# Will this change to a Trainium2 kernel pass its check?

The kernel runs 3 model parts in a row (tinystar, lstm, stablelm) on the 8 cores of one Trainium2 chip. It is written with Tile and Bass and kept as a source tree under src/, which a build step joins into one file. The check builds it, runs it in the instruction-level simulator with the race detector on, and compares the outputs with a reference. The source before the change passes.

## The change

~~~diff
--- a/src/duet.py
+++ b/src/duet.py
@@ -98,13 +98,13 @@
             (self.drive(1, high), self.own_inputs, self.pump(2), self.drive(2, low), self.own_rows(0), self.first_rows(0), self.decode.prepare,
              self.turn(3)),
             (self.pump(3), self.drive(2, high), self.drive(3, low + high), self.warm(2, 7), self.turn(3)),
-            (self.pump(2), self.turned, self.fold(2), self.qkv(0), self.qkv(1), self.rotate, self.stored(y0[0])),
-            (self.own_columns, self.pump(2), self.queries, self.own_rows(2), self.scores(0), self.pump(1), self.new_scores, self.scores(1), self.rows(0),
+            (self.pump(2), self.turned, self.own_rows(2), self.fold(2), self.qkv(0), self.qkv(1), self.rotate, self.stored(y0[0])),
+            (self.own_columns, self.pump(2), self.queries, self.own_rows(3), self.scores(0), self.pump(1), self.new_scores, self.scores(1), self.rows(0),
              self.rows(1), self.weigh(0)),
             (self.pump(3), self.scores(2), self.scores(3), self.rows(2), self.spread(0), self.rows(3), self.weigh(2), self.mixed(0), self.weigh(3),
              self.spread(1), self.spread(2), self.stored(y0[1])),
             (self.pump(2), self.mixed(1), self.spread(3), self.mixed(2), self.qkv(2), self.taken(0), self.decode.new_share, self.mixed(3)),
-            (self.own_rows(3, 4, 5, 6), self.warm(4), pause, self.warm(2), pause, self.warm(2), self.stored(*y0[2:], y1[0])),
+            (self.own_rows(4, 5, 6), self.warm(4), pause, self.warm(2), pause, self.warm(2), self.stored(*y0[2:], *y1[:2])),
         )
     def sends(self):
         ls, sl, out = self.ls, self.sl, self.outputs
@@ -112,7 +112,8 @@
         store = lambda *ns: [lambda: out.store_tokens(*ns)]
         mixes = [lambda: self.exchange.gather(sl.mixall[:].rearrange("p r u b -> p r (u b)"), sl.mixt[:].rearrange("p u b -> p (u b)"))]
         ahead = {2: [lambda: self.exchange.gather(sl.x[:], ls.first[:])], 7: mixes}
-        behind = (first(0), first(1), [], first(2) + store(0), first(3, 0), store(1), [], store(2, 3) + [lambda: out.store_rows(0, act=True)])
+        behind = (first(0), first(1), [], first(2) + store(0), first(3, 0, 1), store(1), [],
+                  store(2, 3) + [lambda: out.store_rows(0, act=True), lambda: out.store_rows(1)])
         return [(ahead.get(n, []), b) for n, b in enumerate(behind)]
     def run(self, outputs):
         self.outputs = outputs
@@ -135,10 +136,9 @@
         output.run(lanes, arena, sl)
         with Section(lanes, "rows") as s:
             self.own_rows(7)(s)
-        rows = [outputs.rows(ls, *at) for at in ((1,), (2,), (3, 0), (3, 1))]
+        rows = [outputs.rows(ls, *at) for at in ((2,), (3, 0), (3, 1))]
         last = sl.y2all[:], sl.y2[:], lambda r: sl.y2all[:, r, :], range(8)
-        self.exchange.to_first(*rows[:3], last, rows[3], settle=ls.y0[:])
-        outputs.store_rows(1, act=True)
+        self.exchange.to_first(*rows[:2], last, rows[2], settle=ls.y0[:])
         outputs.store_last(sl.y2all)
         for at in ((2,), (3, 0), (3, 1)):
             outputs.store_rows(*at)
~~~

## Review

The diff moves own_rows(2) and own_rows(3) earlier, sends row group 1 inside the duet and drops outputs.rows(ls, 1) from the closing exchange. What do the units own_rows and stored of src/duet.py do?

~~~text
$ cat -n src/duet.py | sed -n '1,80p'
1	from src.common import norm
2	from src.common.order import Section
3	from src.common.types import Act
4	from src.common.warm import pause, warm
5	from src.lstm import cell, project, start, steps
6	from src.lstm.config import CELL, FORGET, IN, OUT
7	from src.stablelm import attend, heads, load, output
8	class Early:
9	    def __init__(self, lanes, arena, c, ls, sl, keys, ins, vectors):
10	        self.arena, self.c, self.ls, self.sl, self.keys, self.ins, self.lane = arena, c, ls, sl, keys, ins, vectors
11	    def vectors(self, s):
12	        load.small(s, self.ins, self.sl, self.lane)
13	    def columns(self, s):
14	        load.columns(s, self.arena, self.c, self.sl, 4)
15	    def hidden(self, s):
16	        self.keys.turn(s, 20)
17	    def wait(self, s):
18	        heads.shift(s, self.arena, self.c, self.sl, 0, 4)
19	        heads.fold(s, self.sl, 0)
20	    def hand_over(self, s, ready):
21	        start.turned(s, self.arena, self.c, self.ls, ready)
22	class Duet:
23	    def __init__(self, lanes, arena, c, ls, sl, keys, stream, exchange):
24	        self.lanes, self.arena, self.c, self.ls, self.sl, self.stream, self.exchange = lanes, arena, c, ls, sl, stream, exchange
25	        self.keys, self.decode, self.own = keys, attend.Decode(lanes.nc, arena, c, sl), lanes.dma()
26	    def turn(self, n):
27	        return lambda s: self.keys.turn(s, n)
28	    def pump(self, n, behind=False):
29	        def piece(s):
30	            if behind:
31	                s.sp.wait(s.dve, s.dve.n)
32	            self.stream.pump(s, n, 2)
33	        return piece
34	    def drive(self, i, quarters, step=(0, 1)):
35	        return lambda s: cell.drive(s, self.arena, self.ls, i, quarters, step)
36	    def second_drive(self, s):
37	        self.drive(0, range(4), (1,))(s)
38	    def fold(self, n):
39	        return lambda s: heads.fold(s, self.sl, n)
40	    def warm(self, n, bank=5):
41	        def piece(s):
42	            warm(s, self.arena, bank, self.c.ident[:], self.ls.w_back[:, 0, :], n)
43	            s.done(s.pe, self.c.ident)
44	        return piece
45	    def stored(self, *tensors):
46	        return lambda s: s.hold(s.dve, s.stated + 1, *tensors)
47	    def own_inputs(self, s):
48	        project.own_columns(s, self.c, self.ls, s.dve)
49	    def own_rows(self, *steps):
50	        def piece(s):
51	            for i, n in enumerate(steps):
52	                project.rows(s, self.arena, self.c, self.ls, n, 7 - i % 2, s.dve if i % 2 else s.act)
53	        return piece
54	    def first_rows(self, n):
55	        return lambda s: project.first_rows(s, self.arena, self.ls, n, 6)
56	    def own_columns(self, s):
57	        load.own_input(s, self.c, self.sl, self.own)
58	    def qkv(self, part):
59	        return lambda s: heads.project(s, self.arena, self.c, self.sl, part)
60	    def rotate(self, s):
61	        heads.rotate(s, self.sl)
62	    def queries(self, s):
63	        heads.spread(s, self.arena, self.c, self.sl, self.decode)
64	    def new_scores(self, s):
65	        heads.new_scores(s, self.arena, self.sl)
66	    def scores(self, g):
67	        return lambda s: self.decode.scores(s, g)
68	    def rows(self, *groups):
69	        return lambda s: self.decode.rows(s, *groups)
70	    def weigh(self, g):
71	        return lambda s: self.decode.weigh(s, g)
72	    def largest(self, g):
73	        return lambda s: self.decode.largest(s, g)
74	    def powers(self, g):
75	        return lambda s: self.decode.powers(s, g)
76	    def spread(self, g):
77	        return lambda s: self.decode.spread(s, g)
78	    def mixed(self, g):
79	        return lambda s: self.decode.mix(s, g)
80	    def taken(self, half):
~~~

Lines 49-53 show that own_rows takes bank 7 with s.act for the first step of each call, then bank 6 with s.dve. The first 80 lines stop before the section table. What do the whole tables, sends and run of src/duet.py show about the order of the moved units and gathers?

~~~text
$ cat -n src/duet.py | sed -n '80,148p'
80	    def taken(self, half):
81	        def piece(s):
82	            self.decode.take(s, 2 * half)
83	            self.decode.take(s, 2 * half + 1)
84	        return piece
85	    def total(self, half):
86	        return lambda s: self.decode.total(s, half)
87	    def turned_mix(self, half):
88	        return lambda s: self.decode.turn(s, half)
89	    def ahead(self):
90	        return {0: {FORGET: (self.warm(4),)}, 2: {FORGET: (self.own_rows(1),), IN: (self.first_rows(1),)}, 5: {FORGET: (self.largest(1),), CELL: (self.powers(1),)},
91	                7: {FORGET: (self.taken(1),), CELL: (self.total(0), self.total(1)), OUT: (self.turned_mix(0), self.turned_mix(1))}}
92	    def turned(self, s):
93	        heads.turned(s, self.arena, self.c, self.sl)
94	    def pieces(self):
95	        low, high, y0, y1 = (0, 1), (2, 3), list(self.outputs.y0.values()), self.outputs.y1
96	        return (
97	            (self.second_drive, self.pump(2), self.drive(1, low), self.turn(6)),
98	            (self.drive(1, high), self.own_inputs, self.pump(2), self.drive(2, low), self.own_rows(0), self.first_rows(0), self.decode.prepare,
99	             self.turn(3)),
100	            (self.pump(3), self.drive(2, high), self.drive(3, low + high), self.warm(2, 7), self.turn(3)),
101	            (self.pump(2), self.turned, self.fold(2), self.qkv(0), self.qkv(1), self.rotate, self.stored(y0[0])),
102	            (self.own_columns, self.pump(2), self.queries, self.own_rows(2), self.scores(0), self.pump(1), self.new_scores, self.scores(1), self.rows(0),
103	             self.rows(1), self.weigh(0)),
104	            (self.pump(3), self.scores(2), self.scores(3), self.rows(2), self.spread(0), self.rows(3), self.weigh(2), self.mixed(0), self.weigh(3),
105	             self.spread(1), self.spread(2), self.stored(y0[1])),
106	            (self.pump(2), self.mixed(1), self.spread(3), self.mixed(2), self.qkv(2), self.taken(0), self.decode.new_share, self.mixed(3)),
107	            (self.own_rows(3, 4, 5, 6), self.warm(4), pause, self.warm(2), pause, self.warm(2), self.stored(*y0[2:], y1[0])),
108	        )
109	    def sends(self):
110	        ls, sl, out = self.ls, self.sl, self.outputs
111	        first = lambda n, *rows: [lambda: self.exchange.to_first(*(out.rows(ls, i) for i in rows), kept=[out.tokens(ls, n)])]
112	        store = lambda *ns: [lambda: out.store_tokens(*ns)]
113	        mixes = [lambda: self.exchange.gather(sl.mixall[:].rearrange("p r u b -> p r (u b)"), sl.mixt[:].rearrange("p u b -> p (u b)"))]
114	        ahead = {2: [lambda: self.exchange.gather(sl.x[:], ls.first[:])], 7: mixes}
115	        behind = (first(0), first(1), [], first(2) + store(0), first(3, 0), store(1), [], store(2, 3) + [lambda: out.store_rows(0, act=True)])
116	        return [(ahead.get(n, []), b) for n, b in enumerate(behind)]
117	    def run(self, outputs):
118	        self.outputs = outputs
119	        lanes, arena, c, ls, sl, ahead = self.lanes, self.arena, self.c, self.ls, self.sl, self.ahead()
120	        start.send_inputs(ls, self.exchange)
121	        with Section(lanes, "start_state") as s:
122	            start.start_state(s, arena, c, ls)
123	            for n in (1, 2):
124	                heads.shift(s, arena, c, sl, n, 1 + n)
125	            c.table(s, Act.Exp)
126	            heads.fold(s, sl, 1)
127	        for n, (pieces, sends) in enumerate(zip(self.pieces(), self.sends())):
128	            steps.run(lanes, arena, c, ls, n, self.stream, self.exchange, pieces, sends, ahead.get(n, {}))
129	            if n == 2:
130	                with Section(lanes, "statistics") as s:
131	                    heads.statistics(s, sl)
132	                norm.power(lanes, c, sl, self.exchange.cc.last_trigger)
133	                with Section(lanes, "centre") as s:
134	                    heads.centre(s, sl)
135	        output.run(lanes, arena, sl)
136	        with Section(lanes, "rows") as s:
137	            self.own_rows(7)(s)
138	        rows = [outputs.rows(ls, *at) for at in ((1,), (2,), (3, 0), (3, 1))]
139	        last = sl.y2all[:], sl.y2[:], lambda r: sl.y2all[:, r, :], range(8)
140	        self.exchange.to_first(*rows[:3], last, rows[3], settle=ls.y0[:])
141	        outputs.store_rows(1, act=True)
142	        outputs.store_last(sl.y2all)
143	        for at in ((2,), (3, 0), (3, 1)):
144	            outputs.store_rows(*at)
~~~

Lines 101-107 show own_rows(2) in step 4 and own_rows(3, 4, 5, 6) in step 7; the diff moves own_rows(2) to step 3 and own_rows(3) to step 4, and the gather of rows 1 from line 140 to step 4. Where are to_first, rows, store_rows, settle, kept, y1 and the row tiles defined and used in src/?

~~~text
$ grep -rnE 'to_first|def rows|store_rows|settle|kept|\by1|\.y0\b|rowall|store_tokens|def tokens|def first_rows|all_rows' src
src/duet.py:54:    def first_rows(self, n):
src/duet.py:68:    def rows(self, *groups):
src/duet.py:95:        low, high, y0, y1 = (0, 1), (2, 3), list(self.outputs.y0.values()), self.outputs.y1
src/duet.py:107:            (self.own_rows(3, 4, 5, 6), self.warm(4), pause, self.warm(2), pause, self.warm(2), self.stored(*y0[2:], y1[0])),
src/duet.py:111:        first = lambda n, *rows: [lambda: self.exchange.to_first(*(out.rows(ls, i) for i in rows), kept=[out.tokens(ls, n)])]
src/duet.py:112:        store = lambda *ns: [lambda: out.store_tokens(*ns)]
src/duet.py:115:        behind = (first(0), first(1), [], first(2) + store(0), first(3, 0), store(1), [], store(2, 3) + [lambda: out.store_rows(0, act=True)])
src/duet.py:140:        self.exchange.to_first(*rows[:3], last, rows[3], settle=ls.y0[:])
src/duet.py:141:        outputs.store_rows(1, act=True)
src/duet.py:144:            outputs.store_rows(*at)
src/outputs.py:8:        self.y0 = {cores: nc.dram_tensor(f"y0all{cores[0]}", [P, len(cores), D], BF16) for cores in TOKENS}
src/outputs.py:9:        self.y1 = [nc.dram_tensor(f"y1all{i}", [SEQS, 2, 8 * P], BF16) for i in range(STEPS // 2)]
src/outputs.py:11:        return [t[:, :, :] for t in (*self.y0.values(), *self.y1)]
src/outputs.py:12:    def tokens(self, ls, n):
src/outputs.py:14:        return self.y0[cores][:, :, :], ls.y0[:], lambda r: self.y0[cores][:, r - cores[0], :], cores
src/outputs.py:15:    def rows(self, ls, i, t=None):
src/outputs.py:17:            return self.y1[i][:, :, :], ls.y1[i][:], lambda r: self.y1[i][:, :, r * P:(r + 1) * P], range(8)
src/outputs.py:18:        return self.y1[i][:, t, :], ls.y1[i + t][:, 0, :], lambda r: self.y1[i][:, t, r * P:(r + 1) * P], range(8)
src/outputs.py:19:    def store_tokens(self, *ns):
src/outputs.py:23:            self.nc.sync.dma_start(out=rows, in_=self.y0[cores][:, :, :], max_dma_last_dim=512, cond=self.pid < 1)
src/outputs.py:24:    def store_rows(self, i, *steps, act=False):
src/outputs.py:28:            (self.nc.scalar if act else self.nc.sync).dma_start(out=rows, in_=self.y1[i][:, t, :].rearrange("(r b) n -> b r n", r=8), cond=self.pid < 1)
src/tinystar/start.py:11:def rows_beyond(s, p):
src/tinystar/attend.py:27:    def rows(self, j):
src/tinystar/attend.py:109:    def settle(self, g):
src/tinystar/attend.py:152:            (1, 0): both(2, 1), (1, 1): both(2, 2), (1, 2): (lambda: a.settle(0), *both(2, 0)), (1, 3): base(2, 3),
src/tinystar/attend.py:153:            (1, 4): base(2, 0, 1, 2), (2, 2): (lambda: a.settle(1),)}
src/tinystar/attend.py:177:        a.settle(GROUPS - 1)
src/schedule.py:49:        tinystar.run(lanes, arena, c, ts, stream, exchange, ins, vectors, ls.y0, Early(lanes, arena, c, ls, sl, keys, ins, vectors[1]))
src/common/exchange.py:33:    def to_first(self, *sends, kept=(), settle=None):
src/common/exchange.py:34:        sends = (*kept, *sends)
src/common/exchange.py:43:                    own = self.own if any(mine is other[1] for other in kept) else None
src/common/exchange.py:48:            if settle is not None:
src/common/exchange.py:49:                self.cc.wait_inc(self.own, peer.peer_dma_mask.bit_count(), acquire_for_writing=[settle], block_collective=True)
src/lstm/start.py:10:        k = moves.turn(s, c, ps, [p.y0[:, f * P:(f + 1) * P] for f in range(first, first + n)])
src/lstm/start.py:16:        s.done(lane, p.y0)
src/lstm/start.py:17:    s.done(s.pe, p.y0, c.ident, arena.pairs[3])
src/lstm/project.py:17:def rows(s, arena, c, p, n, bank, lane):
src/lstm/project.py:18:    nc, (y1, t) = s.lanes.nc, p.rows(n)
src/lstm/project.py:26:    k = moves.copy_after(s, lane, y1[:, t, :], ps, (s.pe, k))
(49 lines in all)
~~~

The grep places to_first at line 33 of src/common/exchange.py, with kept and the settle wait on self.own at lines 43-49, and the copy into y1 at line 26 of src/lstm/project.py. Which slots, semaphores, counts and waits does to_first use?

~~~text
$ cat -n src/common/exchange.py | sed -n '1,60p'
1	from concourse import mybir
2	from concourse.replica_groups import get_cc_xor_peer_info
3	from src.common.types import CORES, GROUPS
4	NODE = 128
5	class Exchange:
6	    def __init__(self, tc, sems, buffers):
7	        self.tc, self.used, self.shared = tc, 0, {}
8	        self.open = tc.collective(replica_groups=GROUPS, shared_outs=buffers, sems=sems)
9	    def __enter__(self):
10	        self.cc = self.open.__enter__()
11	        self.own = self.cc.sems[-1]
12	        return self
13	    def __exit__(self, *args):
14	        if args[0] is None:
15	            assert self.used + 1 == len(self.cc.sems), f"{self.used} sends"
16	        return self.open.__exit__(*args)
17	    def gather(self, every, mine, pattern="R p f -> S p R f", hold=False, share=None):
18	        if share is None or share not in self.shared:
19	            self.shared[share] = self.cc.sems[self.used]
20	            self.used += 1
21	        sem = self.shared[share]
22	        inc = self.cc.remote_dma_broadcast_einops(every, mine, remote_sem=sem, repeat=pattern)
23	        self.cc.wait_inc(sem, inc, acquire=[every], block_collective=hold)
24	    def to_peer(self, *sends):
25	        sems = self.cc.sems[self.used:self.used + len(sends)]
26	        self.used += len(sends)
27	        for arm in self.tc.SwitchCoreId([mybir.EngineType.Pool], n=NODE):
28	            peer = get_cc_xor_peer_info(arm.logical, 2)
29	            for sem, (other, mine) in zip(sems, sends):
30	                self.cc.remote_dma(other, mine, remote_sem=sem, pid=peer.peer_pid, routing_id=peer.peer_routing_id, dma_engine_mask=peer.peer_dma_mask)
31	        for sem, (other, _) in zip(sems, sends):
32	            self.cc.wait_inc(sem, get_cc_xor_peer_info(0, 2).peer_dma_mask.bit_count(), acquire=[other])
33	    def to_first(self, *sends, kept=(), settle=None):
34	        sends = (*kept, *sends)
35	        sems = self.cc.sems[self.used:self.used + len(sends)]
36	        self.used += len(sends)
37	        peers = [get_cc_xor_peer_info(r, r) for r in range(CORES)]
38	        for arm in self.tc.SwitchCoreId([mybir.EngineType.Pool], n=NODE):
39	            r = arm.logical % CORES
40	            peer = get_cc_xor_peer_info(arm.logical, r)
41	            for sem, (every, mine, slot, cores) in zip(sems, sends):
42	                if r in cores:
43	                    own = self.own if any(mine is other[1] for other in kept) else None
44	                    self.cc.remote_dma(slot(r), mine, remote_sem=sem, pid=peer.peer_pid, routing_id=peer.peer_routing_id,
45	                                       dma_engine_mask=peer.peer_dma_mask, local_sem=own)
46	                if r == 0:
47	                    self.cc.wait_inc(sem, sum(peers[q].peer_dma_mask.bit_count() for q in cores), acquire=[every])
48	            if settle is not None:
49	                self.cc.wait_inc(self.own, peer.peer_dma_mask.bit_count(), acquire_for_writing=[settle], block_collective=True)
~~~

The same grep places the writer of the y1 row tiles at lines 17-26 of src/lstm/project.py. Which PSUM bank, which input tile and which waits do the moved own_rows(2) and own_rows(3) use there?

~~~text
$ cat -n src/lstm/project.py | sed -n '1,50p'
1	import concourse.bass as bass
2	from src.common import moves
3	from src.common.norm import beside, features
4	from src.common.types import P
5	from src.lstm.config import AHEAD, FT, KT, PER, SEQS
6	FIRST = (slice(0, SEQS), slice(SEQS, P))
7	def own_columns(s, c, p, lane):
8	    copy = s.lanes.nc.scalar.copy if lane is s.act else s.lanes.nc.vector.tensor_copy
9	    for i, n in enumerate(AHEAD):
10	        src = p.xt[i][:].rearrange("p r (n f b) -> p n f r b", f=FT, b=PER)[:, :, bass.ds(c.pid % FT, 1)]
11	        out = p.xown[:, i:i + n, :].rearrange("p n (f r b) -> p n f r b", f=1, r=8)
12	        lane.mark(copy(out, src))
13	    lane.mark(copy(p.natural[:].rearrange("p (b r) -> p r b", r=8), c.ident[0:SEQS, 0:SEQS].rearrange("p (r b) -> p r b", r=8)))
14	    s.give(p.xown.name, lane)
15	    s.hand(lane, p.xown, p.natural)
16	    s.done(lane, c.ident, *p.xt)
17	def rows(s, arena, c, p, n, bank, lane):
18	    nc, (y1, t) = s.lanes.nc, p.rows(n)
19	    ps = arena.bank(bank)[0:SEQS, 0:P]
20	    s.claim(s.pe, bank, p.xown.name)
21	    for k in range(KT):
22	        nc.tensor.matmul(ps, lhsT=p.state[n][:, k, :], rhs=p.w_own[:, k, :], start=k == 0, stop=False)
23	    nc.tensor.matmul(ps, lhsT=p.xown[:, n, :], rhs=c.ident[:], start=False, stop=False)
24	    k = s.pe.mark(nc.tensor.matmul(ps, lhsT=c.ones[:, 0:SEQS], rhs=p.b_out[:], start=False, stop=True))
25	    s.done(s.pe, p.w_own, p.state[n], p.xown, p.b_out, c.ident, c.ones, arena.pairs[bank // 2])
26	    k = moves.copy_after(s, lane, y1[:, t, :], ps, (s.pe, k))
27	    s.give(bank, lane, k)
28	    s.give(("rows", n), lane, k)
29	    s.hand(lane, y1)
30	    s.done(lane, arena.pairs[bank // 2])
31	def first_rows(s, arena, p, n, bank):
32	    nc, part = s.lanes.nc, FIRST[n]
33	    ps = arena.bank(bank)[part, 0:P]
34	    s.claim(s.pe, bank, ("rows", n))
35	    n = s.pe.mark(nc.tensor.matmul(ps, lhsT=p.natural[:, 0:part.stop - part.start], rhs=p.y1[0][:, n, :], start=True, stop=True))
36	    out = p.first[part, :]
37	    s.give(bank, s.dve, moves.copy_after(s, s.dve, features(out), ps, (s.pe, n)))
38	    s.dve.wait_self()
39	    s.dve.mark(nc.vector.bn_stats(beside(out), features(out)))
40	    s.hand(s.pe, p.y1[0])
41	    s.done(s.pe, p.natural, arena.pairs[bank // 2])
42	    s.hand(s.dve, p.first)
43	    s.done(s.dve, arena.pairs[bank // 2])
~~~

to_first, lines 33-49, takes a semaphore per entry and waits on core 0 for every entry; project.rows, lines 17-30, claims a bank, reads p.state[n] and hands y1 over. The table calls steps.run per step. In what order does src/lstm/steps.py place the state gather, the pieces, the Section end and the sends?

~~~text
$ cat -n src/lstm/steps.py | sed -n '1,60p'
1	from src.common.order import Section
2	from src.lstm import cell
3	def run(lanes, arena, c, p, n, stream, exchange, pieces, sends, ahead):
4	    i, t = divmod(n, 2)
5	    with Section(lanes, f"step{n}") as s:
6	        s.early(s.pe, arena.pairs[cell.PAIR[i]])
7	        s.early(s.act, p.gate, p.prod, arena.pairs[cell.PAIR[i]])
8	        s.early(s.dve, p.gate, p.prod, *p.cell, p.send[t])
9	        state = p.state[n - 1] if n else p.h0t
10	        if n == 0:
11	            for q in cell.ORDER:
12	                cell.back(s, arena, p, 0, 0, q, state)
13	        def add(q):
14	            for piece in ahead.get(q, ()):
15	                piece(s)
16	            if n == 0:
17	                cell.drive(s, arena, p, 0, (q,), (0,))
18	                return s.pe.n
19	            return s.pe.mark(cell.back(s, arena, p, i, t, q, state))
20	        cell.advance(s, arena, p, i, t, add)
21	        s.give(p.w_back.name, s.pe)
22	        s.done(s.pe, p.w_back, state, arena.pairs[cell.PAIR[i]])
23	        s.stated = s.dve.n - 1
24	        stream.behind(s, s.dve, s.stated)
25	        for piece in pieces:
26	            piece(s)
27	    for send in sends[0]:
28	        send()
29	    exchange.gather(p.state[n][:], p.send[t][:], share=("state", t))
30	    for send in sends[1]:
31	        send()
~~~

project.rows and first_rows rest on claim, give, hand and done of the Section imported from src/common/order.py; steps.py line 23 sets stated on it. How do these order bank reuse, the hand-over of y1[1] to the gather, and the stored hold on s.stated + 1?

~~~text
$ cat -n src/common/order.py | sed -n '1,80p'
1	class Lane:
2	    def __init__(self, engine, sem):
3	        self.engine, self.sem, self.n, self.seen = engine, sem, 0, {}
4	    def mark(self, inst, by=1):
5	        inst.then_inc(self.sem, by)
6	        self.n += by
7	        return self.n
8	    def wait(self, other, n):
9	        if n > self.seen.get(other, 0):
10	            self.engine.wait_ge(other.sem, n)
11	            self.seen[other] = n
12	    def wait_self(self):
13	        self.wait(self, self.n)
14	class Lanes:
15	    def __init__(self, tc, dmas):
16	        nc = tc.nc
17	        self.tc, self.nc = tc, nc
18	        self.spare = [tc.alloc_semaphore(f"dma{i}") for i in range(dmas)]
19	        self.pe = Lane(nc.tensor, tc.alloc_semaphore("lane_pe"))
20	        self.act = Lane(nc.scalar, tc.alloc_semaphore("lane_act"))
21	        self.dve = Lane(nc.vector, tc.alloc_semaphore("lane_dve"))
22	        self.pool = Lane(nc.gpsimd, tc.alloc_semaphore("lane_pool"))
23	        self.sp = Lane(nc.sync, None)
24	        self.dmas = []
25	    def dma(self):
26	        lane = Lane(None, self.spare.pop(0))
27	        self.dmas.append(lane)
28	        return lane
29	class Section:
30	    def __init__(self, lanes, name):
31	        self.lanes, self.name, self.keys, self.credits, self.arrivals = lanes, name, {}, {}, {}
32	        self.ends, self.hands, self.banks, self.started = {}, [], {}, []
33	        self.pe, self.act, self.dve, self.pool, self.sp = lanes.pe, lanes.act, lanes.dve, lanes.pool, lanes.sp
34	    def _all(self):
35	        return [self.pe, self.act, self.dve, self.pool, self.sp, *self.lanes.dmas]
36	    def __enter__(self):
37	        for lane in self._all():
38	            lane.n, lane.seen = 0, {}
39	        self.guard = self.lanes.tc.tile_critical(name=self.name, done=self.keys)
40	        self.guard.__enter__()
41	        return self
42	    def done(self, lane, *tensors):
43	        self.banks.update({(lane, t.name): (lane.n, t) for t in tensors if t.name.startswith("banks")})
44	        self.ends.setdefault(lane, {}).update((t.name, t) for t in tensors if not t.name.startswith("banks"))
45	    def hand(self, lane, *tensors, skip=0):
46	        self.hands.append((lane, lane.n + skip, tensors))
47	    def alone(self, c, lane, *tensors):
48	        self.hand(lane, *tensors)
49	        if lane is self.act:
50	            self.done(lane, c.spark, c.minus_half)
51	        lane.mark(lane.engine.copy(c.spark[:], c.minus_half[:]) if lane is self.act else lane.engine.engine_nop())
52	    def hold(self, lane, n, *tensors):
53	        self.hands.append((lane, n, tensors))
54	        self.early(self.sp, *tensors)
55	    def early(self, lane, *tensors):
56	        lane.engine.clobber_nop([lane.engine.lower_ap(t[:]) for t in tensors])
57	    def give(self, what, lane, n=None):
58	        self.credits.setdefault(what, []).append((lane, lane.n if n is None else n))
59	    def claim(self, lane, *what):
60	        for one in what:
61	            for other, n in self.credits.pop(one, ()):
62	                lane.wait(other, n)
63	    def arrived(self, lane, tensor):
64	        for dma, n in self.arrivals.get(tensor.name, ()):
65	            lane.wait(dma, n)
66	    def load(self, lane, out, in_, *tensors, engine=None, run=None):
67	        cap = {"max_dma_last_dim": run} if run else {}
68	        n = lane.mark((engine or self.lanes.nc.sync).dma_start(out=out, in_=in_, **cap), 16)
69	        if tensors:
70	            self.done(lane, *tensors)
71	        return n
72	    def __exit__(self, *args):
73	        if args[0] is None:
74	            for (lane, _), (n, bank) in self.banks.items():
75	                self.keys.setdefault((lane.sem, n), []).append(bank[:])
76	            for lane, n, tensors in self.hands:
77	                self.keys.setdefault((lane.sem, min(n, lane.n)), []).extend(t[:] for t in tensors)
78	            for lane in self._all():
79	                if lane.n:
80	                    self.keys.setdefault((lane.sem, lane.n), []).extend(t[:] for t in self.ends.get(lane, {}).values())
~~~

Lines 5-31 of steps.py show state n-1 read in step n and the gather of state n after it; order.py offers give and claim to order bank reuse in a section. Hazards: bank 7 in step 3 and 7, the act/dve order, the y1[1] bytes, the semaphore total. Which banks, gives and claims do turned, fold and project use in heads.py, called at src/duet.py lines 39-93?

~~~text
$ cat -n src/stablelm/heads.py | sed -n '1,78p'
1	from src.common import moves, norm
2	from src.common.types import Act, P, Alu, Axis
3	from src.stablelm.config import BATCH, E, EPS, GROUPS, HEADS, KT, OWN, PER, ROT
4	TURNED = (range(0, 5), range(5, 8))
5	def statistics(s, p):
6	    norm.finish_stats(s, p, EPS, p.x, norm.beside(p.x[:]))
7	def centre(s, p):
8	    out, x = p.xn[:].rearrange("p (r n) -> p r n", n=P), norm.features(p.x[:])
9	    ready = [norm.centre(s, out[:, 4 * h:4 * h + 4], x[:, 4 * h:4 * h + 4], p) for h in range(2)]
10	    s.done(s.dve, p.mv, p.rstd, p.xn, p.x)
11	    return max(ready)
12	def turned(s, arena, c, p):
13	    for h, lane in enumerate((s.dve, s.act)):
14	        tiles = TURNED[h]
15	        s.claim(s.pe, 6 + h)
16	        n = moves.turn(s, c, arena.bank16(6 + h), [p.xn[:, k * P:(k + 1) * P] for k in tiles])
17	        out = p.ht[:, tiles[0]:tiles[-1] + 1, :].rearrange("p k b -> p (k b)")
18	        moves.copy_after(s, lane, out, arena.bank16(6 + h)[:, 0:len(tiles) * P], (s.pe, n))
19	        s.give(6 + h, lane)
20	        s.give(("ht", h), lane)
21	        s.done(lane, p.ht, arena.pairs[3])
22	    s.done(s.pe, p.xn, c.ident, arena.pairs[3])
23	def shift(s, arena, c, p, n, bank):
24	    nc, w = s.lanes.nc, p.w[n]
25	    ps = arena.bank(bank)[:, 0:2]
26	    s.claim(s.pe, bank)
27	    s.arrived(s.pe, w)
28	    for h in range(2):
29	        for k in range(KT):
30	            last = nc.tensor.matmul(ps[:, h:h + 1], lhsT=w[:, k, h * P:(h + 1) * P], rhs=p.shift[:, k:k + 1], start=k + h == 0, stop=k + h == KT,
31	                                    skip_group_check=True)
32	    s.give(w.name, s.pe, s.pe.mark(last))
33	    s.dve.wait(s.pe, s.pe.n)
34	    col = p.shifted[:, 2 * n:2 * n + 2]
35	    s.give(bank, s.dve, moves.copy(s, s.dve, col, ps))
36	    s.dve.wait_self()
37	    for h in range(2):
38	        out = p.bias[:, n * OWN + h * P:n * OWN + (h + 1) * P]
39	        s.dve.mark(nc.vector.scalar_tensor_tensor(out, c.ident[:], col[:, h:h + 1], out, Alu.mult, Alu.add))
40	    s.done(s.pe, w, p.shift, arena.pairs[bank // 2])
41	    s.done(s.dve, p.bias, p.shifted, c.ident, arena.pairs[bank // 2])
42	def fold(s, p, n):
43	    nc, w = s.lanes.nc, p.w[n]
44	    s.claim(s.act, w.name)
45	    for k in range(KT // 2):
46	        s.dve.wait(s.act, s.act.mark(nc.scalar.activation(w[:, k, :], w[:, k, :], Act.Identity, scale=p.gain[:, k:k + 1])))
47	        high = p.gain[:, KT // 2 + k:KT // 2 + k + 1]
48	        s.dve.mark(nc.vector.scalar_tensor_tensor(w[:, k, :], w[:, KT // 2 + k, :], high, w[:, k, :], Alu.mult, Alu.add))
49	    for lane in (s.act, s.dve):
50	        s.done(lane, w, p.gain)
51	def project(s, arena, c, p, n):
52	    nc = s.lanes.nc
53	    bank, cols = 6 + n % 2, slice(n * OWN, (n + 1) * OWN)
54	    s.claim(s.pe, bank)
55	    ps = arena.bank(bank)[:, 0:OWN]
56	    for h in range(2):
57	        s.claim(s.pe, ("ht", h))
58	        for k in TURNED[h]:
59	            nc.tensor.matmul(ps, lhsT=p.ht[:, k, :], rhs=p.w[n][:, k, :], start=k == 0, stop=False)
60	    k = s.pe.mark(nc.tensor.matmul(ps, lhsT=c.ones[:, 0:P], rhs=p.bias[:, cols], start=False, stop=True))
61	    s.give(p.w[n].name, s.pe, k)
62	    lane = s.dve if n % 2 else s.act
63	    s.give(bank, lane, moves.copy_after(s, lane, p.qkv[:, cols], ps, (s.pe, k)))
64	    s.give("qkv", lane)
65	    s.hand(s.pe, p.ht)
66	    s.done(s.pe, p.w[n], p.bias, c.ones, arena.pairs[3])
67	    s.done(lane, p.qkv, arena.pairs[3])
68	def rotate(s, p):
69	    nc = s.lanes.nc
70	    x = p.qkv[:, 0:2 * OWN].rearrange("p (h t r) -> p h t r", h=2 * HEADS, r=ROT)[:, :, 0:2, :]
71	    a, b = (p.rot[:, i, :].rearrange("p (h t r) -> p h t r", t=2, r=ROT) for i in range(2))
72	    s.claim(s.dve, "qkv")
73	    s.dve.wait_self()
74	    s.dve.mark(nc.vector.tensor_tensor(a, x, p.cs[:, 0:2, :].unsqueeze(1).to_broadcast([P, 2 * HEADS, 2, ROT]), Alu.mult))
75	    for t in range(2):
76	        one = p.cs[:, 2 + t:3 + t, :].to_broadcast([P, 2 * HEADS, ROT])
77	        s.dve.mark(nc.vector.tensor_tensor(b[:, :, t, :], x[:, :, 1 - t, :], one, Alu.mult))
78	    s.dve.wait_self()
~~~

project.rows writes y1[:, t, :] and reads p.state[n], p.w_own, p.xown and p.b_out, all now earlier. Which lines of src/lstm place y1, state, w_own, xown and b_out in memory, and which lines rewrite them?

~~~text
$ grep -rnE 'y1\b|\bstate\b ?=|\.state\b|w_own|xown|b_out|natural' src/lstm
src/lstm/start.py:28:    natural = lambda t: t.rearrange("p (k b r) -> p k r b", r=8, b=PER)
src/lstm/start.py:29:    moves.copy_after(s, s.dve, by_core(p.h0t[:]), natural(ps[:, 0:KT * SEQS]), (s.pe, n))
src/lstm/start.py:34:    moves.copy_after(s, s.act, by_core(p.cell[0][:].unsqueeze(1)), natural(ps[:, 0:SEQS]), (s.pe, n))
src/lstm/project.py:11:        out = p.xown[:, i:i + n, :].rearrange("p n (f r b) -> p n f r b", f=1, r=8)
src/lstm/project.py:13:    lane.mark(copy(p.natural[:].rearrange("p (b r) -> p r b", r=8), c.ident[0:SEQS, 0:SEQS].rearrange("p (r b) -> p r b", r=8)))
src/lstm/project.py:14:    s.give(p.xown.name, lane)
src/lstm/project.py:15:    s.hand(lane, p.xown, p.natural)
src/lstm/project.py:18:    nc, (y1, t) = s.lanes.nc, p.rows(n)
src/lstm/project.py:20:    s.claim(s.pe, bank, p.xown.name)
src/lstm/project.py:22:        nc.tensor.matmul(ps, lhsT=p.state[n][:, k, :], rhs=p.w_own[:, k, :], start=k == 0, stop=False)
src/lstm/project.py:23:    nc.tensor.matmul(ps, lhsT=p.xown[:, n, :], rhs=c.ident[:], start=False, stop=False)
src/lstm/project.py:24:    k = s.pe.mark(nc.tensor.matmul(ps, lhsT=c.ones[:, 0:SEQS], rhs=p.b_out[:], start=False, stop=True))
src/lstm/project.py:25:    s.done(s.pe, p.w_own, p.state[n], p.xown, p.b_out, c.ident, c.ones, arena.pairs[bank // 2])
src/lstm/project.py:26:    k = moves.copy_after(s, lane, y1[:, t, :], ps, (s.pe, k))
src/lstm/project.py:29:    s.hand(lane, y1)
src/lstm/project.py:35:    n = s.pe.mark(nc.tensor.matmul(ps, lhsT=p.natural[:, 0:part.stop - part.start], rhs=p.y1[0][:, n, :], start=True, stop=True))
src/lstm/project.py:40:    s.hand(s.pe, p.y1[0])
src/lstm/project.py:41:    s.done(s.pe, p.natural, arena.pairs[bank // 2])
src/lstm/plan.py:12:        self.state = [act.take(f"ls_state{i}", [P, KT, SEQS], BF16) for i in range(STEPS)]
src/lstm/plan.py:15:        self.xown = arena.place("ls_xown", [P, STEPS, SEQS], BF16, h0t)
src/lstm/plan.py:22:        self.y1 = [act.take(f"ls_y1{i}", [SEQS, 2, P], BF16) for i in range(3)] + [act.take(f"ls_y13{i}", [SEQS, 1, P], BF16) for i in range(2)]
src/lstm/plan.py:25:        self.w_own = const.take("ls_w_own", [P, KT, P], BF16)
src/lstm/plan.py:26:        self.b_out = const.take("ls_b_out", [P, P], BF16)
src/lstm/plan.py:29:        self.natural = const.take("ls_natural", [SEQS, SEQS], BF16)
src/lstm/plan.py:39:        return (self.y1[n // 2], n % 2) if n < STEPS - 2 else (self.y1[n - 3], 0)
src/lstm/steps.py:9:        state = p.state[n - 1] if n else p.h0t
src/lstm/steps.py:29:    exchange.gather(p.state[n][:], p.send[t][:], share=("state", t))
src/lstm/load.py:13:    b_in, b_out = Load(p.b_in, (p.b_in[:], bias)), Load(p.b_out, (p.b_out[0:1, :], b_row))
src/lstm/load.py:15:    w_own = own(c.pid, ins["lstm_w_o"].rearrange("(k p) (c u) -> p c k u", p=P, c=8)).rearrange("p c k u -> p (c k) u")
src/lstm/load.py:18:            b_in, b_out, Load(p.w_own, (p.w_own[:], w_own))]
~~~

heads.py lines 15-19 and 52-63 show claim and give on banks 6 and 7 around own_rows(2), which claims bank 7 at project.py line 20: no bank race there. plan.py lines 12-25 place state, y1 and w_own. Where do y1[1], state[2], state[3] and w_own lie?

~~~text
$ cat -n src/lstm/plan.py | sed -n '1,42p'
1	from src.common.types import BF16, F32, P
2	from src.common.norm import STATS
3	from src.lstm.config import AHEAD, FT, HID, KT, PER, SEQS, STEPS
4	class Plan:
5	    def inputs(self, n, k):
6	        src = self.xt[0] if n == 0 else self.xt[1]
7	        return src[:].rearrange("p r (n f b) -> p n f r b", f=FT, b=PER)[:, max(n - 1, 0), k]
8	    def __init__(self, arena):
9	        early = arena.region("act", skip=3072)
10	        self.xt = [early.take(f"ls_xt{i}", [P, 8, n * FT * PER], BF16) for i, n in enumerate(AHEAD)]
11	        act = arena.region("act", skip=12 * 1024)
12	        self.state = [act.take(f"ls_state{i}", [P, KT, SEQS], BF16) for i in range(STEPS)]
13	        h0t = act.at
14	        self.h0t = act.take("ls_h0t", [P, KT, SEQS], BF16)
15	        self.xown = arena.place("ls_xown", [P, STEPS, SEQS], BF16, h0t)
16	        act = arena.region("act", skip=36 * 1024)
17	        self.send = [act.take(f"ls_send{i}", [P, SEQS], BF16) for i in range(2)]
18	        self.cell = [act.take(f"ls_cell{i}", [P, SEQS], F32) for i in range(2)]
19	        self.gate = act.take("ls_gate", [P, 4, SEQS], F32)
20	        self.prod = act.take("ls_prod", [P, 2, SEQS], F32)
21	        self.xsend = act.take("ls_xsend", [P, STEPS, FT, PER], BF16)
22	        self.y1 = [act.take(f"ls_y1{i}", [SEQS, 2, P], BF16) for i in range(3)] + [act.take(f"ls_y13{i}", [SEQS, 1, P], BF16) for i in range(2)]
23	        self.y0 = arena.region("act", skip=46080).take("y0", [P, FT * P], BF16)
24	        const = arena.region("const", skip=11 * 1024)
25	        self.w_own = const.take("ls_w_own", [P, KT, P], BF16)
26	        self.b_out = const.take("ls_b_out", [P, P], BF16)
27	        self.b_in = const.take("ls_b_in", [4, P], BF16)
28	        self.b_gate = const.take("ls_b_gate", [P, 4], F32)
29	        self.natural = const.take("ls_natural", [SEQS, SEQS], BF16)
30	        raw = arena.region("raw")
31	        self.w_in = raw.take("ls_w_in", [P, KT, 4 * P], BF16)
32	        self.w_back = raw.take("ls_w_back", [P, KT, 4 * P], BF16)
33	        keys = arena.region("keys", skip=60 * 1024 + P)
34	        self.h0 = [keys.take(f"ls_h0{i}", [SEQS, HID // 2], BF16) for i in range(2)]
35	        late = arena.region("ring", skip=62 * 1024)
36	        self.c0 = late.take("ls_c0", [SEQS, P], BF16)
37	        self.first = late.take("ls_first", [P, P // 2 + STATS], F32)
38	    def rows(self, n):
39	        return (self.y1[n // 2], n % 2) if n < STEPS - 2 else (self.y1[n - 3], 0)
~~~

Lines 45-46, 101 and 107 of duet.py and lines 52-56 of order.py show s.hold reserving DRAM tensors on sp through clobber_nop, now for y1[1] too, and to_first orders arrivals through cc.wait_inc. Where in lib/concourse are wait_inc and clobber_nop defined?

~~~text
$ grep -rnE 'def (wait_inc|clobber_nop|remote_dma|_remote_dma|collective)\b|block_collective|acquire_for_writing' lib/concourse
(library or docs, not printed)
~~~

plan.py lines 16-23 put y1 in region act from skip 36 KiB, after send, cell, gate, prod and xsend; who lived there before was not in it. The lib grep pointed to wait_inc in tile.py from line 727, left unread. Which src/stablelm tiles lie in region act and could share the bytes of y1[1] in step 3?

~~~text
$ grep -rnE 'region\(|place\(|act\.take|act\.at|late\.take|skip=' src/stablelm/plan.py
8:        const = arena.region("const", skip=14 * KB + 512)
19:        self.w = [arena.region("ring", skip=skip * KB).take(f"sl_w{n}", [P, KT, OWN], BF16) for n, skip in (("q", 0), ("k", 45), ("v", 54))]
20:        self.w_o = arena.region("ring", skip=45 * KB).take("sl_w_o", [P, KT, OWN], BF16)
21:        keys = arena.region("keys")
23:        keys = arena.region("keys", skip=P)
26:        self.values = [arena.region(name, skip=skip).take(f"sl_v{i}", [P, CHUNK, RUN], BF16) for i, (name, skip) in enumerate(places)]
27:        early = arena.region("act")
33:        early = arena.region("act", skip=26112)
37:        early = arena.region("act", skip=26112 + 4 * KB)
42:        assert early.at <= arena.region("act", skip=36 * KB).at
43:        late = arena.region("act", skip=7 * KB)
44:        self.y2all = late.take("sl_y2all", [P, 8, OWN], BF16)
45:        self.xn = arena.region("act", skip=43904).take("sl_xn", [P, HALF], BF16)
46:        dead = arena.region("const", skip=2 * KB)
52:        assert dead.at <= arena.region("const", skip=11 * KB).at
53:        late = arena.region("act", skip=34 * KB)
54:        self.mixb = late.take("sl_mixb", [P, OWN], BF16)
55:        self.mixt = late.take("sl_mixt", [P, 2, P], BF16)
56:        self.y2 = late.take("sl_y2", [P, OWN], BF16)
57:        late = arena.region("act", skip=3 * KB)
58:        self.mixall = late.take("sl_mixall", [P, 8, 2, P], BF16)
~~~

The grep showed, in src/stablelm/plan.py, xn at 43904, mixb, mixt and y2 from 34 KiB, an assert that an early region ends by 36 KiB, and y2all from 7 KiB, none visibly meeting y1. The bodies of wait_inc and clobber_nop were left unread. Does the changed kernel pass the check?

## Verdict

1. The change moves own_rows(2) to step 3 and own_rows(3) to step 4, sends y1[1] after step 4 instead of at the end, and stores it after step 7.
2. Input state: steps.py line 9 already reads state[n-1] in step n, after the gather of line 29, so state[2] and state[3] are ready.
3. Bank 7 in step 3: heads.turned gives it at line 19, project.rows claims it at line 20 and gives it at line 27, and qkv(1) claims it at heads.py line 54. In step 7 each own_rows call claims and gives in the same way.
4. y1[1]: halves t=0 and t=1 are both copied by act, and hand (project.py line 29) comes after the second copy, before the send. The grep over src/lstm shows no later writer of y1[1]. plan.py puts y1 after 36 KiB; the stablelm placements printed do not visibly meet it, though other folders were not read.
5. Semaphores: the step 4 call goes from 2 entries to 3 and the last call from 5 to 4, so the sum stays 7 and the assert of exchange.py line 15 is unaffected. Each entry has its own semaphore.
6. Store: stored now reserves y1[0] and y1[1] on sp, and core 0 acquires y1all1 at exchange.py line 47.
7. Open: the y1 send is given no local semaphore of the kernel's own (`local_sem` is None at exchange.py lines 43-45), and wait_inc and clobber_nop were not read. y1[0] follows the same pattern, which closes nothing, but no later writer was found. This weighs most and likely comes out harmless.

Forecast: passes.

## The check

~~~text
tile_stack_tinystar_lstm_stablelm.py: 35 modules, 1836 lines
Relative error of output 0 in the simulator: 4.566e-03
Relative error of output 1 in the simulator: 4.889e-03
Relative error of output 2 in the simulator: 6.002e-03
1 passed
~~~

## What the pass rests on

The changed kernel passed, with the largest relative error 6.002e-03. In heads.turned line 19 gives banks 6 and 7, and own_rows(2) now claims bank 7 right after it. Does moves.turn or moves.copy_after, both called there, make PE wait for act in any other way?

~~~text
$ grep -rnE '.*' src/common/moves.py
1:from src.common.types import P
2:def turn(s, c, out, tiles, rows=slice(0, P)):
3:    n, at = rows.stop - rows.start, 0
4:    for t in tiles:
5:        cols = t.shape[-1]
6:        last = s.lanes.nc.tensor.transpose(out[0:cols, at:at + n], t, c.ident[rows, rows])
7:        at += n
8:    return s.pe.mark(last)
9:def copy(s, lane, out, in_):
10:    nc = s.lanes.nc
11:    return lane.mark((nc.scalar.copy if lane is s.act else nc.vector.tensor_copy)(out, in_))
12:def copy_after(s, lane, out, in_, *counts):
13:    for other, n in counts:
14:        lane.wait(other, n)
15:    return copy(s, lane, out, in_)
~~~

moves.py lines 2-15 show that turn makes no wait and copy_after makes only the copying engine wait, so PE gets no wait for act there. In the changed step 3 the claim at project.py line 20 meets the give of heads.py line 19. What does the check report when that give is taken away?

The give at heads.py line 19 carries the count of act's copy out of bank 7, and the claim at project.py line 20 makes PE wait for it before own_rows(2) writes the same bank. The qkv projections also wait on the ht credits of lines 20 and 57, own_rows(2) does not. Without the give, PE can start its matmul in bank 7 while act still reads the transposed tiles of xn, and no semaphore orders the two, so the race detector should report the pair.

~~~diff
--- a/src/stablelm/heads.py
+++ b/src/stablelm/heads.py
@@ -16,7 +16,6 @@
         n = moves.turn(s, c, arena.bank16(6 + h), [p.xn[:, k * P:(k + 1) * P] for k in tiles])
         out = p.ht[:, tiles[0]:tiles[-1] + 1, :].rearrange("p k b -> p (k b)")
         moves.copy_after(s, lane, out, arena.bank16(6 + h)[:, 0:len(tiles) * P], (s.pe, n))
-        s.give(6 + h, lane)
         s.give(("ht", h), lane)
         s.done(lane, p.ht, arena.pairs[3])
     s.done(s.pe, p.xn, c.ident, arena.pairs[3])
~~~

The build likely succeeds, and the run should fail with a data race (RaceCondition) on PSUM bank 7 between the PE matmul of own_rows(2), project.py line 22, and the act copy called at heads.py line 18.

~~~text
tile_stack_tinystar_lstm_stablelm.py: 35 modules, 1835 lines
E   concourse.bass_interp.WorkerRaceCondition: Worker process crashed during simulation: 1 (exit code 1), 3 (exit code 1), 4 (exit code 1), 5 (exit code 1), 6 (exit code 1), 7 (exit code 1), 8 (exit code 1)
E   Worker 1 raised bass_rust.PsumBankConflict: PSUM bank conflict (core 0): Activation READ(banks67) and the earlier PE WRITE(banks67) both use PSUM bank 7, partitions 0-31, and nothing orders them: the earlier instruction is PE instruction #1437 and engine Activation is only synchronized with PE instructions through #1430. Two engines may not access one 2048-byte PSUM bank within the same 32-partition quadrant at the same time, reads included and whether or not their bytes overlap (here partitions 0-95 on PE and 0-127 on Activation): the bank is one single-ported RAM per partition and the hardware does not arbitrate. On trn2 the NEFF runs to completion and NRT reports TRAINIUM_NC_ERROR_TYPE_PSUM_COLLISION (NRT_EXEC_COMPLETED_WITH_ERR, code 1004), a colliding read can return corrupted data and a colliding Activation or DVE write is mostly dropped; measured for every pairing of a PE write, an Activation read or write and a DVE read or write in one block, clean across quadrants and across banks. Order the two with a semaphore wait, or put them on different banks. (neuron-cc's schedule
E   Prior Instruction I-3974 :  PE Matmult out=[dt.float32@banks67_set+512:[[1024, 96], [1, 128]]] in=[dt.bfloat16@timed_kernel/ls_w_own_171_set+768:[[1024, 128], [1, 128]], dt.bfloat16@timed_kernel/ls_state2_150_set+576:[[768, 128], [1, 96]]] start_tensor_calc=False stop_tensor_calc=False tile_size=(128, 128) tile_position=(0, 0)  layer=timed_kernel
E   Current Instruction I-3967 : ACT TensorCopy wait:S[DMAHOSTGEN0_88]>=64 out=[dt.bfloat16@timed_kernel/sl_ht_249_set+640:[[1024, 128], [1, 384]]] in=[dt.bfloat16@banks67_set+1024:[[2048, 128], [1, 384]]]  update:S[lane_act]++1 layer=timed_kernel
E   Prior WRITE AP: PhysicalAccessPattern(ap=[[1024, 96], [1, 128]], offset=512, dtype=dt.float32, dynamic_ap_info=None, memref='banks67', memsetref='banks67_set', shape_register=None, bass_ap=None)
E   Current READ AP: PhysicalAccessPattern(ap=[[2048, 128], [1, 384]], offset=1024, dtype=dt.bfloat16, dynamic_ap_info=None, memref='banks67', memsetref='banks67_set', shape_register=None, bass_ap=None)
E   Prior Instruction Traceback:
E     File "test_sim_stack_tinystar_lstm_stablelm.py", line 1161, in test_tile_stack_tinystar_lstm_stablelm
E       _rtest()
E     File "test_sim_stack_tinystar_lstm_stablelm.py", line 867, in test_tile_stack_tinystar_lstm_stablelm
E       _ret = tile_stack_tinystar_lstm_stablelm_kernel(tc, ins, outs)
E     File "src/main.py:10, in tile_stack_tinystar_lstm_stablelm_kernel
E       schedule__run(tc, ins, outs)
E     File "src/schedule.py:50, in schedule__run
E       duet__Duet(lanes, arena, c, ls, sl, keys, stream, exchange).run(outputs)
E     File "src/duet.py:129, in run
E       lstm_steps__run(lanes, arena, c, ls, n, self.stream, self.exchange, pieces, sends, ahead.get(n, {}))
E     File "src/lstm/steps.py:26, in lstm_steps__run
E       piece(s)
E     File "src/duet.py:52, in piece
E       lstm_project__rows(s, self.arena, self.c, self.ls, n, 7 - i % 2, s.dve if i % 2 else s.act)
E     File "src/lstm/project.py:22, in lstm_project__rows
E       nc.tensor.matmul(ps, lhsT=p.state[n][:, k, :], rhs=p.w_own[:, k, :], start=k == 0, stop=False)
E   Current Instruction Traceback:
E     File "test_sim_stack_tinystar_lstm_stablelm.py", line 1161, in test_tile_stack_tinystar_lstm_stablelm
E       _rtest()
E     File "test_sim_stack_tinystar_lstm_stablelm.py", line 867, in test_tile_stack_tinystar_lstm_stablelm
E       _ret = tile_stack_tinystar_lstm_stablelm_kernel(tc, ins, outs)
E     File "src/main.py:10, in tile_stack_tinystar_lstm_stablelm_kernel
E       schedule__run(tc, ins, outs)
E     File "src/schedule.py:50, in schedule__run
E       duet__Duet(lanes, arena, c, ls, sl, keys, stream, exchange).run(outputs)
E     File "src/duet.py:129, in run
E       lstm_steps__run(lanes, arena, c, ls, n, self.stream, self.exchange, pieces, sends, ahead.get(n, {}))
E     File "src/lstm/steps.py:26, in lstm_steps__run
E       piece(s)
E     File "src/duet.py:93, in turned
E       stablelm_heads__turned(s, self.arena, self.c, self.sl)
E     File "src/stablelm/heads.py:18, in stablelm_heads__turned
E       common_moves__copy_after(s, lane, out, arena.bank16(6 + h)[:, 0:len(tiles) * common_types__P], (s.pe, n))
...
E       return common_moves__copy(s, lane, out, in_)
E     File "src/common/moves.py:11, in common_moves__copy
E       return lane.mark((nc.scalar.copy if lane is s.act else nc.vector.tensor_copy)(out, in_))
E   (The other workers' errors are in this exception's `raised`, and on stderr.)
1 failed
~~~

## Why

In step 3 of the changed kernel, heads.turned has act copy PSUM bank 7 out, and own_rows(2) then writes that bank from PE. The give at src/stablelm/heads.py line 19 and the claim at src/lstm/project.py line 20 make PE wait on lane_act for that copy. With the give removed, Worker 1 raised PsumBankConflict on the pair forecast, the copy of line 18 and the matmul of line 22. The runs do not isolate the earlier send of y1[1], its source bytes or its store.

To carry away: in these runs a PE write to bank 7 placed behind the act copy of heads.turned held where a give and a claim put the copy first, and failed where own_rows(2) followed with nothing ordering the two.

Read before the verdict: src/duet.py:1-80, src/duet.py:80-148, src/common/exchange.py:1-60, src/lstm/project.py:1-50, src/lstm/steps.py:1-60, src/common/order.py:1-80, src/stablelm/heads.py:1-78, src/lstm/plan.py:1-42.
